# Will this change to a Trainium2 kernel pass its check?

The kernel runs 3 model parts in a row (falcon3, mt5d, qwen306) on the 8 cores of one Trainium2 chip. It is written with Tile and Bass and kept as a source tree under src/, which a build step joins into one file. The check builds it, runs it in the instruction-level simulator with the race detector on, and compares the outputs with a reference. The source before the change passes.

## The change

~~~diff
--- a/src/common/arena.py
+++ b/src/common/arena.py
@@ -6,8 +6,9 @@
 BANK = 2048
 ALIGN = 32
 class Buf:
-    def __init__(self, name, shape, dtype, first, last, rows=P):
+    def __init__(self, name, shape, dtype, first, last, rows=P, inside=None):
         self.name, self.shape, self.dtype, self.first, self.last, self.rows = name, shape, dtype, first, last, rows
+        self.inside = inside
     @property
     def nbytes(self):
         n = mybir.dt.size(self.dtype)
@@ -50,7 +51,8 @@
     def __init__(self, tc, stack, bufs):
         self.bufs = {b.name: b for b in bufs}
         assert len(self.bufs) == len(bufs), "two buffers share a name"
-        self.offsets = pack(bufs)
+        self.offsets = pack([b for b in bufs if not b.inside])
+        self.offsets.update({b.name: self.offsets[b.inside[0]] + b.inside[1] for b in bufs if b.inside})
         self.pool = stack.enter_context(tc.sbuf_pool(name="arena", bufs=1))
         self.psum = stack.enter_context(tc.psum_pool(name="banks", bufs=1))
         self.made, self.count = {}, 0
--- a/src/falcon3/plan.py
+++ b/src/falcon3/plan.py
@@ -11,7 +11,7 @@
     "falcon3_w_up": (None, EVERY),
     "falcon3_w_down": (EVERY, None),
 }
-GU_LAST = ("C2", "C2", "C2", "C2")
+GU_LAST = ("C2", "C2", "C3", "C3")
 def bufs():
     out = [
         Buf("f.x", (2, WIDTH), BF, "in", "qkv"),
@@ -50,8 +50,8 @@
         n = width(i)
         out += [
             Buf(f"f.hid{i}", (HID_CHUNKS, n), BF, "C0" if i else "gu0", "C3" if i else "C2"),
-            Buf(f"f.part{i}", (CHUNKS, n), BF, "C2" if i else "C0", "C4" if i else "C3"),
-            Buf(f"f.parts{i}", (8, 2, n), BF, "C2" if i else "gu2", "C5" if i else "C3"),
+            Buf(f"f.part{i}", (CHUNKS, n), BF, "C2" if i else "C0", "C4" if i else "C2"),
+            Buf(f"f.parts{i}", (8, 2, n), BF, "C2" if i else "gu2", "C5" if i else "C2"),
             Buf(f"f.x2b{i}", (2, n), BF, "C1", "C5"),
             Buf(f"f.x2s{i}", (8, 2, n), BF, "C3" if i else "C1", "end"),
             Buf(f"f.y{i}", (WIDTH,), BF, "C5", "end", rows=n),
--- a/src/mt5d/plan.py
+++ b/src/mt5d/plan.py
@@ -8,13 +8,13 @@
 LATE = "C2"
 GATES = ("C2", "C3", "C4")
 def bufs():
-    out = [Buf(f"m.{w}", (CHUNKS, 128), BF, "C1" if w == "w_cq" else "gu0", "C1" if w in ("w_ck", "w_cv") else "end") for w in HEADS]
+    out = [Buf(f"m.{w}", (CHUNKS, 128), BF, "gu0" if w in HEADS[:3] else "C1", "C1" if w in ("w_ck", "w_cv") else "end") for w in HEADS]
     out += [
-        Buf("m.mem", (SOURCE // 128, 768), BF, "gu0", "C1"),
-        Buf("m.memT", (CHUNKS, SOURCE), BF, "C0", "C1"),
+        Buf("m.mem", (SOURCE // 128, 768), BF, "C1", "C1"),
+        Buf("m.memT", (CHUNKS, SOURCE), BF, "C1", "C1"),
         Buf("m.ckT", (SOURCE,), BF, "C0", "end"),
         Buf("m.cv", (SOURCE // 128, 128), BF, "C0", "end"),
-        Buf("m.w_o", (CHUNKS, 768), BF, "gu0", "end"),
+        Buf("m.w_o", (CHUNKS, 768), BF, "C1", "end"),
         Buf("m.w_co", (CHUNKS, 768), BF, LATE, "end"),
         Buf("m.w_gu", (2, CHUNKS, 256), BF, LATE, "end"),
         Buf("m.w_dn", (HID_CHUNKS, 768), BF, LATE, "end"),
@@ -55,11 +55,12 @@
 def memory(dst, k):
     return [(dst[:], k.ins["mt5d_mem"][:, :].rearrange("(t p) d -> p t d", p=128))]
 def loads():
-    head = {w: Load("C1" if w == "w_cq" else "gu0", f"m.{w}", head_columns(w)) for w in HEADS}
+    head = {w: Load("gu0" if w in HEADS[:3] else "C1", f"m.{w}", head_columns(w)) for w in HEADS}
     return [
-        *(head[w] for w in ("w_k", "w_q", "w_v", "w_ck", "w_cv")),
-        Load("gu0", "m.mem", memory),
-        Load("gu0", "m.w_o", rows("mt5d_w_o")),
+        *(head[w] for w in ("w_k", "w_q", "w_v")),
+        Load("C1", "m.mem", memory),
+        *(head[w] for w in ("w_ck", "w_cv")),
+        Load("C1", "m.w_o", rows("mt5d_w_o")),
         head["w_cq"],
         Load(LATE, "m.w_co", rows("mt5d_w_co")),
         Load(LATE, "m.w_gu", gate_up),
--- a/src/qwen306/attend.py
+++ b/src/qwen306/attend.py
@@ -7,7 +7,7 @@
     s = k.ps_wide(0, [P, keys], F32)
     for lo, hi in ((0, CACHE), (CACHE, keys)):
         for b in range(SEQS):
-            rhs = a["q.kT_past"][:, b, :] if lo == 0 else a["q.qkT"][:, 2, b : b + 1]
+            rhs = a[f"q.kT{b // 2}"][:, b % 2, :] if lo == 0 else a["q.qkT"][:, 2, b : b + 1]
             nc.tensor.matmul(s[:ROWS, lo:hi], lhsT=a["q.qz"][:, b, :], rhs=rhs, start=b == 0, stop=b == SEQS - 1)
     p = attention.softmax(k, s[:ROWS, :], ROWS, keys)
     yield 4.0, 2.0
--- a/src/qwen306/keys.py
+++ b/src/qwen306/keys.py
@@ -3,13 +3,13 @@
 from src.qwen306.config import BLOCKS, SCALE, SEQS
 def turn_cache(k):
     nc, a = k.nc, k.arena
-    for b in range(0, SEQS, 2):
+    for b in range(SEQS // 2):
         ps = k.ps(1, [P, 2, BLOCKS, P], BF)
         for i in range(2):
             for j in range(BLOCKS):
-                nc.tensor.transpose(ps[:, i, j, :], a["q.k_past"][:, b + i, j, :], k.c.ident[:])
-        out = a["q.kT_past"][:, b : b + 2, :].rearrange("p b (j c) -> p b j c", j=BLOCKS)
-        if b % 4:
+                nc.tensor.transpose(ps[:, i, j, :], a[f"q.k{b}"][:, i, j, :], k.c.ident[:])
+        out = a[f"q.kT{b}"][:].rearrange("p b (j c) -> p b j c", j=BLOCKS)
+        if b % 2:
             nc.vector.tensor_copy(out, ps[:])
         else:
             nc.scalar.copy(out, ps[:])
--- a/src/qwen306/plan.py
+++ b/src/qwen306/plan.py
@@ -13,11 +13,14 @@
     "qwen306_w_up": (None, EVERY),
     "qwen306_w_down": (EVERY, None),
 }
+PAIRS = SEQS // 2
+PAIR_BYTES = 2 * CACHE * 2
 def bufs():
     return [
-        Buf("q.k_past", (SEQS, BLOCKS, 128), BF, "C3", "C4"),
+        Buf("q.cache", (PAIRS + 1, 2 * CACHE), BF, "C3", "C5"),
+        *(Buf(f"q.k{i}", (2, BLOCKS, 128), BF, "C3", "C4", inside=("q.cache", PAIR_BYTES * (i + 1))) for i in range(PAIRS)),
+        *(Buf(f"q.kT{i}", (2, CACHE), BF, "C3", "C5", inside=("q.cache", PAIR_BYTES * i)) for i in range(PAIRS)),
         Buf("q.v_past", (SEQS, BLOCKS, 128), BF, "C4", "C5"),
-        Buf("q.kT_past", (SEQS, CACHE), BF, "C3", "C5"),
         Buf("q.w_q", (CHUNKS, 256), BF, "C3", "C4"),
         Buf("q.w_k", (CHUNKS, 128), BF, "C3", "C4"),
         Buf("q.w_v", (CHUNKS, 128), BF, "C3", "C4"),
@@ -50,11 +53,16 @@
         src = k.ins["qwen306_" + name][:, :, :, :].rearrange("b k (p j) e -> p (b k) j e", p=128)
         return [(dst[:, b : b + 8], src[:, b : b + 8]) for b in range(0, SEQS, 8)]
     return pairs
+def key_pair(i):
+    def pairs(dst, k):
+        src = k.ins["qwen306_k_past"][:, :, :, :].rearrange("b k (p j) e -> p (b k) j e", p=128)
+        return [(dst[:], src[:, 2 * i : 2 * i + 2])]
+    return pairs
 def gate_up(dst, k):
     return [(dst[:, i], k.ins[f"qwen306_w_{x}"][:, :].rearrange("(c p) n -> p c n", p=128)) for i, x in enumerate(("gate", "up"))]
 def loads():
     return [
-        Load("C3", "q.k_past", cache("k_past")),
+        *(Load("C3", f"q.k{i}", key_pair(i)) for i in range(PAIRS)),
         Load("C3", "q.w_k", rows("qwen306_w_k")),
         Load("C3", "q.w_q", rows("qwen306_w_q")),
         Load("C3", "q.w_v", rows("qwen306_w_v")),
--- a/src/schedule.py
+++ b/src/schedule.py
@@ -19,7 +19,7 @@
 from src.qwen306 import mlp as q_mlp
 from src.qwen306 import qkv as q_qkv
 LATENCY = 4.0
-SLOW = 10.0
+SLOW = 6.0
 def start(k):
     k.stream.enter("in")
     f_inputs.fetch(k)
@@ -54,13 +54,13 @@
         for n, _ in enumerate(f_mlp.part(k, 0, i, scales)):
             if i == 0 and n == 1:
                 scales[0] = f_wo.scales(k, 0)
-        if i == 2:
+        if i == 1:
             f_wo.project(k, 1)
 def lane_a(k):
     yield from f_down.parts(k, 0)
-    yield "dnA"
     yield 0, SLOW
     yield from f_down.total(k, 0)
+    yield "x2A"
     yield 0, SLOW
 def lane_b(k, scales):
     f_wo.normalise(k, 1)
@@ -107,8 +107,8 @@
     f_down.chain_part(k)
     k.c.make_pairs(k)
     q_keys.tables(k)
-    fill.add(then(m_memory.run(k), ["mem"]), "mem")
-    fill.add(then(lane_a(k), mt5_lane(k, 1)), "dnA", "self1")
+    fill.add(then(lane_a(k), mt5_lane(k, 1)), "x2A", "self1")
+    fill.add(then(late(k, "C1", m_memory.run(k)), ["mem"]), "mem")
     fill.add(then(lane_b(k, scales), mt5_lane(k, 2)), *(f"gu{i}" for i in range(PARTS)), "dnB")
     fill.add(then(late(k, "C3", q_keys.turn_cache(k)), ["keys"]), "keys")
     for lane in range(2):
@@ -125,12 +125,12 @@
     fill.chain(m_project.run(k, 0, a["m.w_o"], a["m.mixes0"], a["m.x0"], a["m.x1T0"], a["m.x1b0"]))
     fill.chain(m_cross.run(k, 0))
     fill.run(LATENCY)
-    fill.until("dnA", "gu0", "gu1", "gu2", "gu3")
+    fill.until("x2A", "gu0", "gu1")
     k.stream.enter("C3")
     fill.chain(m_project.run(k, 0, a["m.w_co"], a["m.cmixes0"], a["m.x1T0"], a["m.x2T0"], a["m.x2b0"]))
     fill.chain(m_mlp.run(k, 0))
     fill.run(LATENCY)
-    fill.until("dnB")
+    fill.until("gu2", "gu3", "dnB")
     k.stream.enter("C4")
     m_output.chain_total(k)
     fill.chain(q_qkv.run(k))
~~~

## Review

The diff places q.k{i} and q.kT{i} inside one q.cache buffer through the new inside argument of Buf in src/common/arena.py. How does Arena pack offsets, create each tile, and does anything there order two tiles that share bytes?

~~~text
$ cat -n src/common/arena.py | sed -n '1,80p'
1	from random import Random
2	from concourse import mybir
3	from src.common.steps import WHEN
4	from src.common.types import P
5	LIMIT = 187 * 1024
6	BANK = 2048
7	ALIGN = 32
8	class Buf:
9	    def __init__(self, name, shape, dtype, first, last, rows=P):
10	        self.name, self.shape, self.dtype, self.first, self.last, self.rows = name, shape, dtype, first, last, rows
11	    @property
12	    def nbytes(self):
13	        n = mybir.dt.size(self.dtype)
14	        for d in self.shape:
15	            n *= d
16	        return -(-n // ALIGN) * ALIGN
17	def place(order):
18	    placed, top = [], 0
19	    for b in order:
20	        lo, hi = WHEN[b.first], WHEN[b.last]
21	        assert lo <= hi, b.name
22	        rivals = sorted((at, at + o.nbytes) for at, o in placed if WHEN[o.first] <= hi and lo <= WHEN[o.last])
23	        at = 0
24	        for start, end in rivals:
25	            if at + b.nbytes <= start:
26	                break
27	            at = max(at, end)
28	        placed.append((at, b))
29	        top = max(top, at + b.nbytes)
30	    return {b.name: at for at, b in placed}, top
31	def pack(bufs):
32	    rng, best = Random(7), (None, 1 << 30)
33	    for i in range(2000):
34	        spread = 0.02 * (i % 50)
35	        order = sorted(bufs, key=lambda b: -b.nbytes * (WHEN[b.last] - WHEN[b.first] + 1) ** (0.5 * (i % 3)) * rng.uniform(1 - spread, 1))
36	        offsets, top = place(order)
37	        if top < best[1]:
38	            best = offsets, top
39	        if top <= LIMIT:
40	            break
41	    assert best[1] <= LIMIT, f"the plan needs {best[1]} bytes a partition"
42	    return best[0]
43	class Ring:
44	    def __init__(self, *banks):
45	        self.banks, self.n = banks, 0
46	    def next(self):
47	        self.n += 1
48	        return self.banks[(self.n - 1) % len(self.banks)]
49	class Arena:
50	    def __init__(self, tc, stack, bufs):
51	        self.bufs = {b.name: b for b in bufs}
52	        assert len(self.bufs) == len(bufs), "two buffers share a name"
53	        self.offsets = pack(bufs)
54	        self.pool = stack.enter_context(tc.sbuf_pool(name="arena", bufs=1))
55	        self.psum = stack.enter_context(tc.psum_pool(name="banks", bufs=1))
56	        self.made, self.count = {}, 0
57	    def __getitem__(self, name):
58	        if name not in self.made:
59	            b = self.bufs[name]
60	            self.made[name] = self.pool.tile([b.rows, *b.shape], b.dtype, name=name.replace(".", "_"), tag=name, offset=self.offsets[name])
61	        return self.made[name]
62	    def bank(self, ring, shape, dtype, banks=1):
63	        i = ring.next() if isinstance(ring, Ring) else ring
64	        self.count += 1
65	        return self.psum.tile(list(shape), dtype, name=f"ps{self.count}", tag=f"bank{i}x{banks}", offset=i * BANK)
~~~

Arena packs by the first and last steps of each Buf (lines 17-42) and makes each tile at its offset on first use (lines 57-61); these lines order no accesses, so that half stays open. From the hunks of src/schedule.py: in what order do the lanes stand, and which names does each mark by yield?

~~~text
$ cat -n src/schedule.py | sed -n '20,99p'
20	from src.qwen306 import qkv as q_qkv
21	LATENCY = 4.0
22	SLOW = 10.0
23	def start(k):
24	    k.stream.enter("in")
25	    f_inputs.fetch(k)
26	    k.c.load_tables(k)
27	    k.stream.enter("qkv")
28	    f_inputs.fetch_own(k)
29	    gains.load(k, "late", k.nc.gpsimd)
30	    gains.build(k, "early")
31	    f_inputs.normalise(k, 0)
32	    f_inputs.tables(k)
33	def falcon_attention(k):
34	    for name in "kq":
35	        f_qkv.turned(k, 0, name)
36	    p0 = f_attend.probabilities(k, 0)
37	    f_qkv.values(k, 0)
38	    f_inputs.normalise(k, 1)
39	    f_attend.mix(k, 0, p0)
40	    k.stream.enter("att")
41	    for name in "kq":
42	        f_qkv.turned(k, 1, name)
43	    f_qkv.values(k, 1)
44	    f_inputs.own_columns(k)
45	    gains.build(k, "late")
46	    f_wo.project(k, 0)
47	    k.stream.enter("wo")
48	    p1 = f_attend.probabilities(k, 1)
49	    f_attend.mix(k, 1, p1)
50	def falcon_mlp(k, scales):
51	    f_wo.normalise(k, 0)
52	    for i in range(PARTS):
53	        k.stream.enter(f"gu{i}")
54	        for n, _ in enumerate(f_mlp.part(k, 0, i, scales)):
55	            if i == 0 and n == 1:
56	                scales[0] = f_wo.scales(k, 0)
57	        if i == 2:
58	            f_wo.project(k, 1)
59	def lane_a(k):
60	    yield from f_down.parts(k, 0)
61	    yield "dnA"
62	    yield 0, SLOW
63	    yield from f_down.total(k, 0)
64	    yield 0, SLOW
65	def lane_b(k, scales):
66	    f_wo.normalise(k, 1)
67	    yield 0, 2.0
68	    scales[1] = f_wo.scales(k, 1)
69	    for i in range(PARTS):
70	        yield from f_mlp.part(k, 1, i, scales)
71	        yield f"gu{i}"
72	    yield 0, 2.0
73	    yield from f_down.parts(k, 1)
74	    yield "dnB"
75	    yield 0, SLOW
76	    yield from f_down.total(k, 1)
77	    yield 0, SLOW
78	def then(*gens):
79	    for g in gens:
80	        yield from g
81	def mt5_lane(k, lane):
82	    a = k.arena
83	    yield from gate(k, GATES[0])
84	    m_memory.clear(k, lane)
85	    yield from m_self.run(k, lane)
86	    yield 0, SLOW
87	    yield f"self{lane}"
88	    yield from gate(k, GATES[1])
89	    yield from m_project.run(k, lane, a["m.w_o"], a[f"m.mixes{lane}"], m_self.source(k, lane), a[f"m.x1T{lane}"], a[f"m.x1b{lane}"])
90	    yield from m_cross.run(k, lane)
91	    yield 0, SLOW
92	    yield from gate(k, GATES[2])
93	    yield from m_project.run(k, lane, a["m.w_co"], a[f"m.cmixes{lane}"], a[f"m.x1T{lane}"], a[f"m.x2T{lane}"], a[f"m.x2b{lane}"])
94	    yield from m_mlp.run(k, lane)
95	    yield 0, SLOW
96	    yield from m_output.total(k, lane)
97	    yield from m_output.write(k, lane)
98	def late(k, step, gen):
99	    yield from gate(k, step)
~~~

Those lines showed the lanes, each marking names by yield, but stopped before the order of until and enter. From lane_a and the hunk at line 107: what is chained and waited for between C0 and C4?

~~~text
$ cat -n src/schedule.py | sed -n '98,165p'
98	def late(k, step, gen):
99	    yield from gate(k, step)
100	    yield from gen
101	def run(k):
102	    a, fill, scales = k.arena, Fill(k), {}
103	    start(k)
104	    falcon_attention(k)
105	    falcon_mlp(k, scales)
106	    k.stream.enter("C0")
107	    f_down.chain_part(k)
108	    k.c.make_pairs(k)
109	    q_keys.tables(k)
110	    fill.add(then(m_memory.run(k), ["mem"]), "mem")
111	    fill.add(then(lane_a(k), mt5_lane(k, 1)), "dnA", "self1")
112	    fill.add(then(lane_b(k, scales), mt5_lane(k, 2)), *(f"gu{i}" for i in range(PARTS)), "dnB")
113	    fill.add(then(late(k, "C3", q_keys.turn_cache(k)), ["keys"]), "keys")
114	    for lane in range(2):
115	        fill.add(late(k, "C6", f_down.output(k, lane)))
116	    fill.add(late(k, "C5", m_output.write(k, 0)))
117	    fill.run(LATENCY)
118	    k.stream.enter("C1")
119	    m_memory.clear(k, 0)
120	    f_down.chain_total(k, a["m.x0"][:])
121	    fill.chain(m_self.run(k, 0))
122	    fill.run(LATENCY)
123	    fill.until("mem")
124	    k.stream.enter("C2")
125	    fill.chain(m_project.run(k, 0, a["m.w_o"], a["m.mixes0"], a["m.x0"], a["m.x1T0"], a["m.x1b0"]))
126	    fill.chain(m_cross.run(k, 0))
127	    fill.run(LATENCY)
128	    fill.until("dnA", "gu0", "gu1", "gu2", "gu3")
129	    k.stream.enter("C3")
130	    fill.chain(m_project.run(k, 0, a["m.w_co"], a["m.cmixes0"], a["m.x1T0"], a["m.x2T0"], a["m.x2b0"]))
131	    fill.chain(m_mlp.run(k, 0))
132	    fill.run(LATENCY)
133	    fill.until("dnB")
134	    k.stream.enter("C4")
135	    m_output.chain_total(k)
136	    fill.chain(q_qkv.run(k))
137	    fill.until("keys")
138	    k.stream.enter("C5")
139	    fill.chain(q_attend.run(k))
140	    fill.run(LATENCY)
141	    k.stream.enter("C6")
142	    fill.chain(q_mlp.hidden(k))
143	    fill.run(LATENCY)
144	    k.stream.enter("C7")
145	    q_mlp.output(k)
146	    fill.finish()
~~~

The printed src/schedule.py lines use gate, fill.until and fill.add, whose bodies are not yet shown. Where in src are gate, until, chain, enter and the WHEN table defined?

~~~text
$ grep -rnE 'def (gate|until|chain|enter|add|run|parts|total|turn_cache|part)\(|WHEN =|STEPS =|EVERY =|GU_LAST' src
src/schedule.py:101:def run(k):
src/qwen306/mlp.py:5:def total(k, parts):
src/qwen306/attend.py:4:def run(k):
src/qwen306/qkv.py:4:def run(k):
src/qwen306/keys.py:4:def turn_cache(k):
src/common/stream.py:12:    def enter(self, step):
src/common/steps.py:1:STEPS = ("in", "qkv", "att", "wo", "gu0", "gu1", "gu2", "gu3", "C0", "C1", "C2", "C3", "C4", "C5", "C6", "C7", "end")
src/common/steps.py:2:WHEN = {s: i for i, s in enumerate(STEPS)}
src/common/fill.py:5:    def add(self, gen, *names):
src/common/fill.py:17:    def run(self, us):
src/common/fill.py:26:    def until(self, *names):
src/common/fill.py:35:    def chain(self, gen):
src/common/fill.py:39:def gate(k, step):
src/common/types.py:9:EVERY = ("core_a", "core_b", "hbm")
src/mt5d/selfattn.py:13:def run(k, lane):
src/mt5d/cross.py:5:def run(k, lane):
src/mt5d/output.py:9:def total(k, lane):
src/mt5d/mlp.py:5:def run(k, lane):
src/mt5d/project.py:3:def run(k, lane, w, gathered, x, out32, out16):
src/mt5d/memory.py:4:def run(k):
src/mt5d/norms.py:4:def run(k, lane, x, key, column=False):
src/falcon3/down.py:17:def parts(k, lane):
src/falcon3/down.py:33:def total(k, lane):
src/falcon3/mlp.py:4:def part(k, lane, i, scales):
src/falcon3/plan.py:14:GU_LAST = ("C2", "C2", "C2", "C2")
src/falcon3/plan.py:37:        out.append(Buf(f"f.gu{i}", (2, CHUNKS, 256), BF, ("in", "att", "wo", "wo")[i], GU_LAST[i]))
src/falcon3/plan.py:47:            Buf(f"f.h{i}", (CHUNKS, n), BF, "C0" if i else "wo", GU_LAST[-1] if i else "gu3"),
~~~

The grep placed gate, until, chain, add and run in src/common/fill.py and the steps in src/common/steps.py, and run() in src/schedule.py lines 117-146 gave the order of waits. Can until, with the new mark x2A and the marks gu0 and gu1, run past a closed gate or miss a mark?

~~~text
$ cat -n src/common/fill.py | sed -n '1,60p'
1	from src.common.steps import WHEN
2	class Fill:
3	    def __init__(self, k):
4	        self.k, self.now, self.threads, self.done, self.held = k, 0.0, [], set(), None
5	    def add(self, gen, *names):
6	        self.threads.append([gen, self.now, set(names)])
7	    def piece(self, thread):
8	        got = next(thread[0], None)
9	        self.held = thread if isinstance(got, tuple) and not got[1] else None
10	        if got is None:
11	            self.threads.remove(thread)
12	        elif isinstance(got, str):
13	            self.done.add(got)
14	        else:
15	            self.now += got[0]
16	            thread[1] = self.now + got[1]
17	    def run(self, us):
18	        end = self.now + us
19	        while self.now < end and self.threads:
20	            ready = [self.held] if self.held else [t for t in self.threads if t[1] <= self.now]
21	            if ready:
22	                self.piece(ready[0])
23	            else:
24	                self.now = min(end, min(t[1] for t in self.threads))
25	        self.now = max(self.now, end)
26	    def until(self, *names):
27	        for name in names:
28	            while name not in self.done:
29	                thread = self.held or next(t for t in self.threads if name in t[2])
30	                self.now = max(self.now, thread[1])
31	                self.piece(thread)
32	    def finish(self):
33	        while self.threads:
34	            self.run(1.0)
35	    def chain(self, gen):
36	        for cost, wait in gen:
37	            self.now += cost
38	            self.run(wait)
39	def gate(k, step):
40	    while WHEN[k.stream.step] < WHEN[step]:
41	        yield 0, 0.5
~~~

The same grep pointed to parts at line 17 and total at line 33 of src/falcon3/down.py, which the lane_a hunk delays or pulls forward. Which tiles and engines do parts and total of lane 0 use?

~~~text
$ cat -n src/falcon3/down.py | sed -n '1,75p'
1	from src.common import dense
2	from src.common.types import ALU, BF, F32, P, X
3	from src.falcon3.config import CHUNKS, FIRST, MLP_LANES, NEXT_CHUNKS, source, width
4	def chain_part(k):
5	    a = k.arena
6	    ps = k.ps(0, [P, NEXT_CHUNKS, FIRST], F32)
7	    hids = [x[:, 0:FIRST] for x in dense.chunks(a["f.hid0"])]
8	    for m in range(NEXT_CHUNKS):
9	        dense.turned(k, ps[:, m, :], a["f.w_dn"], hids, m * P)
10	    k.stream.hold(k.nc.vector.tensor_copy(a["f.partC"][:], ps[:]))
11	    k.ex.gather("f.partsC", "f.partC")
12	def chain_total(k, out):
13	    nc, a = k.nc, k.arena
14	    total = k.temp([P, NEXT_CHUNKS, FIRST], F32, "total")
15	    nc.vector.tensor_reduce(out=total[:], in_=a["f.partsC"][:].rearrange("p r c n -> p c n r"), axis=X, op=ALU.add)
16	    nc.vector.tensor_add(out, total[:], a["f.x1s0"][:, 0:NEXT_CHUNKS, 0:FIRST])
17	def parts(k, lane):
18	    nc, a, n = k.nc, k.arena, width(lane)
19	    hids = dense.chunks(a[f"f.hid{lane}"])
20	    per = 512 // n
21	    for group in range(CHUNKS // per):
22	        ps = k.ps(1, [P, per, n], F32)
23	        for i in range(per):
24	            dense.turned(k, ps[:, i, :], a["f.w_dn"], hids, (per * group + i) * P)
25	            yield n * 0.0048, 0
26	        out = a[f"f.part{lane}"][:, per * group : per * group + per, :]
27	        if group % 2:
28	            nc.vector.tensor_copy(out, ps[:])
29	        else:
30	            nc.scalar.copy(out, ps[:])
31	        yield 0, 0.1
32	    k.ex.scatter(f"f.parts{lane}", f"f.part{lane}")
33	def total(k, lane):
34	    nc, a, n = k.nc, k.arena, width(lane)
35	    src, tokens = source(lane)
36	    ps = k.ps(1, [P, 2, n], F32)
37	    for r in range(8):
38	        nc.tensor.matmul(ps[:], lhsT=k.c.ident[:], rhs=a[f"f.parts{lane}"][:, r], start=r == 0, stop=r == 7)
39	    nc.vector.tensor_add(a[f"f.x2b{lane}"][:], ps[:], a[f"f.x1T{src}"][:, :, tokens])
40	    k.ex.gather(f"f.x2s{lane}", f"f.x2b{lane}")
41	    yield n * 0.0087, 0.1
42	def output(k, lane):
43	    nc, a, n = k.nc, k.arena, width(lane)
44	    lo, hi = MLP_LANES[lane]
45	    x2 = a[f"f.x2s{lane}"][:].rearrange("p r c n -> p (r c) n")
46	    for half in range(2):
47	        ps = k.ps(1, [P, 8, P], BF)
48	        for c in range(8):
49	            nc.tensor.transpose(ps[:n, c, :], x2[:, 8 * half + c, :], k.c.ident[:])
50	        out = a[f"f.y{lane}"][:, 1024 * half : 1024 * half + 1024].rearrange("t (c e) -> t c e", c=8)
51	        if half:
52	            nc.vector.tensor_copy(out, ps[:n])
53	        else:
54	            nc.scalar.copy(out, ps[:n])
55	        yield 0.55, 0.1
56	    nc.sync.dma_start(out=k.outs[0][lo:hi, :], in_=a[f"f.y{lane}"][:])
~~~

The printed grep showed f.gu and f.h using GU_LAST at lines 37 and 47 of src/falcon3/plan.py. Which steps do the loads and buffers of this plan carry, and do f.part0, f.parts0, f.h1 and f.gu outlive their users?

~~~text
$ cat -n src/falcon3/plan.py | sed -n '1,80p'
1	from src.common.arena import Buf
2	from src.common.stream import Load, rows
3	from src.common.types import BF, EVERY, F32
4	from src.falcon3.config import CHUNKS, FIRST, HID_CHUNKS, LANES, MLP_LANES, NEXT, NEXT_CHUNKS, PARTS, WIDTH, width
5	SHARDS = {
6	    "falcon3_w_q": (None, EVERY),
7	    "falcon3_w_k": (None, EVERY[:2]),
8	    "falcon3_w_v": (None, EVERY[:2]),
9	    "falcon3_w_o": (None, EVERY),
10	    "falcon3_w_gate": (None, EVERY),
11	    "falcon3_w_up": (None, EVERY),
12	    "falcon3_w_down": (EVERY, None),
13	}
14	GU_LAST = ("C2", "C2", "C2", "C2")
15	def bufs():
16	    out = [
17	        Buf("f.x", (2, WIDTH), BF, "in", "qkv"),
18	        Buf("f.junk", (WIDTH,), BF, "in", "qkv"),
19	        Buf("f.hT", (CHUNKS, 256), BF, "in", "qkv"),
20	        Buf("f.own", (2, 256), BF, "in", "att"),
21	        Buf("f.ownT", (2, 256), F32, "in", "gu2"),
22	        Buf("f.trig", (2, 2, 128), BF, "in", "in"),
23	        Buf("f.cos", (2, 256), F32, "in", "qkv"),
24	        Buf("f.sin", (2, 2, 256), F32, "in", "qkv"),
25	        Buf("f.w_k", (CHUNKS, 256), BF, "in", "qkv"),
26	        Buf("f.w_q", (CHUNKS, 256), BF, "in", "qkv"),
27	        Buf("f.w_v", (CHUNKS, 256), BF, "in", "qkv"),
28	        Buf("f.w_o", (CHUNKS, 256), BF, "in", "gu2"),
29	        Buf("f.w_dn", (HID_CHUNKS, WIDTH), BF, "wo", "C3"),
30	        Buf("f.kT", (2, 256), BF, "qkv", "att"),
31	        Buf("f.qT", (2, 256), BF, "qkv", "att"),
32	        Buf("f.v", (2, 256), BF, "qkv", "att"),
33	        Buf("f.partC", (NEXT_CHUNKS, FIRST), BF, "C0", "C1"),
34	        Buf("f.partsC", (8, NEXT_CHUNKS, FIRST), BF, "in", "C1"),
35	    ]
36	    for i in range(PARTS):
37	        out.append(Buf(f"f.gu{i}", (2, CHUNKS, 256), BF, ("in", "att", "wo", "wo")[i], GU_LAST[i]))
38	    for i, (lo, hi) in enumerate(LANES):
39	        n = hi - lo
40	        out += [
41	            Buf(f"f.mix{i}", (2, n), BF, "att", "wo"),
42	            Buf(f"f.mixes{i}", (CHUNKS, n), BF, "in", "gu2" if i else "wo"),
43	            Buf(f"f.x1T{i}", (2, n), F32, "wo", "C5"),
44	            Buf(f"f.x1b{i}", (2, n), BF, "wo", "C3" if i else "gu1"),
45	            Buf(f"f.x1s{i}", (CHUNKS, n), BF, "in", "C1"),
46	            Buf(f"f.sq{i}", (CHUNKS, n), BF, "C0" if i else "wo", "C1" if i else "gu2"),
47	            Buf(f"f.h{i}", (CHUNKS, n), BF, "C0" if i else "wo", GU_LAST[-1] if i else "gu3"),
48	        ]
49	    for i in range(len(MLP_LANES)):
50	        n = width(i)
51	        out += [
52	            Buf(f"f.hid{i}", (HID_CHUNKS, n), BF, "C0" if i else "gu0", "C3" if i else "C2"),
53	            Buf(f"f.part{i}", (CHUNKS, n), BF, "C2" if i else "C0", "C4" if i else "C3"),
54	            Buf(f"f.parts{i}", (8, 2, n), BF, "C2" if i else "gu2", "C5" if i else "C3"),
55	            Buf(f"f.x2b{i}", (2, n), BF, "C1", "C5"),
56	            Buf(f"f.x2s{i}", (8, 2, n), BF, "C3" if i else "C1", "end"),
57	            Buf(f"f.y{i}", (WIDTH,), BF, "C5", "end", rows=n),
58	        ]
59	    return out
60	def gate_up(part):
61	    def pairs(dst, k):
62	        cols = slice(part * 256, part * 256 + 256)
63	        views = [k.ins[f"falcon3_w_{x}"][:, :].rearrange("(c p) n -> p c n", p=128)[:, :, cols] for x in ("gate", "up")]
64	        return [(dst[:, i], v) for i, v in enumerate(views)]
65	    return pairs
66	def loads():
67	    out = [
68	        Load("qkv", "f.w_k", rows("falcon3_w_k")),
69	        Load("qkv", "f.w_q", rows("falcon3_w_q")),
70	        Load("qkv", "f.w_v", rows("falcon3_w_v")),
71	        Load("qkv", "f.w_o", rows("falcon3_w_o")),
72	    ]
73	    out += [Load(step, f"f.gu{i}", gate_up(i)) for i, step in enumerate(("qkv", "att", "wo", "wo"))]
74	    out.append(Load("wo", "f.w_dn", rows("falcon3_w_down", cols=(0, NEXT))))
75	    return out + [Load("C1", "f.w_dn", rows("falcon3_w_down", cols=(NEXT, WIDTH)))]
~~~

src/falcon3/plan.py lines 74-75 load f.w_dn twice, columns 0 to NEXT at wo and NEXT to WIDTH at C1, while parts (down.py lines 17-32) has no gate. From k.stream.enter and Load: when is a C1 load issued, on which queue, and what orders it with earlier readers?

~~~text
$ cat -n src/common/stream.py | sed -n '1,60p'
1	from concourse import mybir
2	from src.common.steps import STEPS
3	class Load:
4	    def __init__(self, step, buf, pairs, queue="sync"):
5	        self.step, self.buf, self.pairs, self.queue = step, buf, pairs, queue
6	class Stream:
7	    def __init__(self, k, loads):
8	        self.k, self.step, self.held = k, STEPS[0], None
9	        self.by_step = {s: [] for s in STEPS}
10	        for load in loads:
11	            self.by_step[load.step].append(load)
12	    def enter(self, step):
13	        self.step = step
14	        for load in self.by_step[step]:
15	            for dst, src in load.pairs(self.k.arena[load.buf], self.k):
16	                dma = getattr(self.k.nc, load.queue).dma_start(out=dst, in_=src)
17	                if self.held is not None and load.queue == "sync":
18	                    info = mybir.DependencyInfo(mybir.DependencyClass.Sync, mybir.DependencyReason.DATA)
19	                    self.k.tc.add_manual_dep(dma.ins, self.held.ins.name, info, reason="a send goes first")
20	                    self.held = None
21	    def hold(self, ready):
22	        self.held = ready
23	def rows(name, chunks=None, cols=None):
24	    def pairs(dst, k):
25	        src = k.ins[name][:, :].rearrange("(c p) n -> p c n", p=128)
26	        if chunks is not None:
27	            src = src[:, chunks[0] : chunks[1], :]
28	        if cols is not None:
29	            src, out = src[:, :, cols[0] : cols[1]], dst[:, :, cols[0] : cols[1]]
30	            return [(out, src)]
31	        return [(dst, src)]
32	    return pairs
~~~

parts yields n*0.0048 per chunk and fill.run advances by it, so the first column past NEXT matters. What values do FIRST, NEXT, NEXT_CHUNKS, WIDTH, CHUNKS, LANES, MLP_LANES and width have in falcon3?

~~~text
$ grep -rnE . src/falcon3/config.py
1:LANES = ((0, 128), (128, 256))
2:MLP_LANES = ((0, 128), (128, 256))
3:TOKENS = 256
4:WIDTH = 2048
5:CHUNKS = WIDTH // 128
6:HEAD = 256
7:OWN = 256
8:HID = 1024
9:HID_CHUNKS = HID // 128
10:PARTS = 4
11:NEXT = 768
12:NEXT_CHUNKS = NEXT // 128
13:FIRST = 16
14:SCALE = 0.0625
15:def source(lane):
16:    lo, hi = MLP_LANES[lane]
17:    return lo // 128, slice(lo % 128, lo % 128 + hi - lo)
18:def width(lane):
19:    return MLP_LANES[lane][1] - MLP_LANES[lane][0]
~~~

enter issues each load at its step; n is 128 and NEXT is 768, so chunk index 6 is the first past it. From parts: do dense.turned and dense.chunks read columns m*P to m*P+P of f.w_dn, and is there a guard?

~~~text
$ grep -rnE . src/common/dense.py
1:def turned(k, ps, w, xs, col, start=True, stop=True, width=128):
2:    last = len(xs) - 1
3:    for c, x in enumerate(xs):
4:        k.nc.tensor.matmul(ps, lhsT=w[:, c, col : col + width], rhs=x, start=start and c == 0, stop=stop and c == last)
5:def straight(k, ps, w, xs, lo, hi, start=True, stop=True):
6:    last = len(xs) - 1
7:    for c, x in enumerate(xs):
8:        k.nc.tensor.matmul(ps, lhsT=x, rhs=w[:, c, lo:hi], start=start and c == 0, stop=stop and c == last)
9:def chunks(x):
10:    return [x[:, c, :] for c in range(x.shape[1])]
~~~

The old order puts m_memory.run ahead of lane_a during C0, lines 110-111 of src/schedule.py. How much time do its yields cost, so did it keep parts below chunk index 6 before C1, and which buffers does it read?

~~~text
$ grep -rnE . src/mt5d/memory.py
1:from src.common import dense
2:from src.common.types import BF, F32, P
3:from src.mt5d.config import BLOCKS, CHUNKS
4:def run(k):
5:    nc, a = k.nc, k.arena
6:    mem, memT = a["m.mem"], a["m.memT"]
7:    for t in range(len(BLOCKS)):
8:        ps = k.ps(1, [P, CHUNKS, P], BF)
9:        for c in range(CHUNKS):
10:            nc.tensor.transpose(ps[:, c, :], mem[:, t, c * P : c * P + P], k.c.ident[:])
11:        out = memT[:, :, t * P : t * P + P]
12:        if t % 2:
13:            nc.vector.tensor_copy(out, ps[:])
14:        else:
15:            nc.scalar.copy(out, ps[:])
16:        yield 0.4, 0.1
17:    for lo, hi in ((0, 512), (512, 640)):
18:        ps = k.ps(1, [P, hi - lo], F32)
19:        dense.turned(k, ps[:], a["m.w_ck"], dense.chunks(memT[:, :, lo:hi]), 0)
20:        nc.scalar.copy(a["m.ckT"][:, lo:hi], ps[:])
21:        yield (hi - lo) * 0.003, 0.1
22:    for group in ((0, 1, 2, 3), (4,)):
23:        ps = k.ps(1, [P, len(group), P], F32)
24:        for i, t in enumerate(group):
25:            dense.straight(k, ps[:, i, :], a["m.w_cv"], dense.chunks(memT[:, :, t * P : t * P + P]), 0, P)
26:            yield 0.4, 0
27:        nc.vector.tensor_copy(a["m.cv"][:, group[0] : group[-1] + 1, :], ps[:])
28:        yield 0, 0.1
29:def clear(k, *lanes):
30:    for lane in lanes:
31:        for name in ("q", "cq"):
32:            k.nc.gpsimd.memset(k.arena[f"m.{name}{lane}"][:], 0.0)
~~~

parts ends in k.ex.scatter and total calls k.ex.gather; both come after the gather of f.partsC, which chain_part issues before the fill threads run, with or without the change. Where are scatter and gather defined, and which semaphores and counts do they use?

~~~text
$ grep -rnE 'def |sem|wait|\.inc|held|queue|gpsimd|nc\.' src/common/exchange.py
5:    def __init__(self, k):
8:    def send(self, to, out, mine, alone=False, **pattern):
10:        nc.gpsimd.remote_dma_broadcast_einops(out, mine, remote_sem=arrived.sem, **pattern)
11:        nc.gpsimd.remote_wait_inc(arrived, ARRIVALS, acquire=[self.k.arena[to][:]], data_deps_only=not alone)
12:    def gather(self, to, what, mine=None, alone=False):
15:    def scatter(self, to, what):
17:def merge(ap):
19:def flat(tile):
~~~

src/common/dense.py line 4 reads columns m*P to m*P+128 with no guard; the old memory pieces that ran in C0 cost 0.4, so chunk index 5 reached 4.4864 and chunk index 6 came past C0. src/common/exchange.py has one send with ARRIVALS, but its semaphore sharing was not opened, so that hazard stays open, as does Tile's ordering of the q.cache overlap. Does the changed kernel read unloaded f.w_dn?

## Verdict

1. The change puts lane_a first among the fill threads and gates m_memory.run at C1. f_down.parts (src/falcon3/down.py 17-32) has no gate. src/falcon3/plan.py 74-75 load f.w_dn columns 0-767 at wo and 768-2047 at C1; Stream.enter issues the latter after the C0 fill.run(4.0), schedule.py 117-118.
2. Before: memory took 0.4, four chunks of 128*0.0048 = 0.6144 reached 2.8576, memory again 3.2576, chunk indices 4 and 5 reached 3.872 and 4.4864. The run ended before index 6, which starts at column 768. Only this timing guarded it.
3. Now: four chunks reach 2.4576, the copy waits until 2.5576, the gated threads and lane_b cost 0, indices 4 and 5 reach 3.172 and 3.7864. As 3.7864 < 4.0 (fill.py 19), index 6 is emitted in C0. dense.py 4 reads columns 768-895 of f.w_dn before their load is emitted. No wait can supply these bytes. This fires.
4. q.cache: key pair i lies at slot i+1, kT i at slot i, so kT i overwrites pair i-1 after its transposes in program order; Tile's ordering of overlapping tiles was not read. Open, likely ordered.
5. The moved scatter and gather: semaphore sharing between sends was not read. Open, lighter.
6. f.part0 and f.parts0 end at C2: until("x2A") stands before enter("C3"), lines 128-129. gu2, gu3 and f.h1 extend to C3 and are awaited before C4. Closed.

Forecast: bad read.

## The check

~~~text
tile_stack_falcon3_mt5d_qwen306.py: 39 modules, 1370 lines
E   concourse.bass_interp.WorkerFailure: Worker process crashed during simulation: 1 (exit code 1), 2 (exit code 1), 3 (exit code 1), 4 (exit code 1), 5 (exit code 1), 6 (exit code 1), 7 (exit code 1), 8 (exit code 1)
E   Worker 1 raised RuntimeError: Attempt to read data for sbuf tensor f_w_dn_518 (id: 60) accessed memory that's potentially conflicting with
E     - f_w_v_138 (debug: Some(OpDebugInfo(OpDebugInfoData { op_name: None, tensorizer_id: None, filename: Some("tile_stack_falcon3_mt5d_qwen306.py"), lineno: Some(79), bass_funcname: Some("common_arena__Arena.__getitem__"), kernel_name: Some("test_tile_stack_falcon3_mt5d_qwen306:timed_kernel"), 
E    [len(self.mem_ids) = 331]
E   caused by RuntimeError: in instruction I-4416: OpDebugInfo(OpDebugInfoData { op_name: None, tensorizer_id: None, filename: Some("tile_stack_falcon3_mt5d_qwen306.py"), lineno: Some(464), bass_funcname: Some("common_dense__turned"), kernel_name: Some("test_tile_stack_falcon3_mt5d_qwen306:timed_kernel"), 
E   (The other workers' errors are in this exception's `raised`, and on stderr.)
1 failed
~~~

## Finding the cause

The run did read f.w_dn before its C1 load: the message names f_w_dn_518 against f_w_v_138 in common_dense turned. The printed lane_b calls f_wo.normalise and f_wo.scales, and f.x1s1 and f.sq1 end at C1. Which tiles do normalise and scales read, and does either yield?

~~~text
$ grep -rnE . src/falcon3/wo.py
1:from src.common import dense, gains, norm
2:from src.common.types import ACT, F32, P
3:from src.falcon3.config import CHUNKS, LANES, WIDTH
4:def project(k, lane):
5:    nc, a = k.nc, k.arena
6:    lo, hi = LANES[lane]
7:    ps = k.ps(lane, [P, 2, hi - lo], F32)
8:    for c in range(2):
9:        dense.turned(k, ps[:, c, :], a["f.w_o"], dense.chunks(a[f"f.mixes{lane}"]), c * P)
10:    own = a["f.ownT"][:, :, lo:hi]
11:    k.stream.hold(nc.vector.tensor_add(a[f"f.x1b{lane}"][:], ps[:], own))
12:    k.ex.gather(f"f.x1s{lane}", f"f.x1b{lane}", alone=lane == 0)
13:    nc.vector.tensor_add(a[f"f.x1T{lane}"][:], ps[:], own)
14:def normalise(k, lane):
15:    nc, a = k.nc, k.arena
16:    x, gain = a[f"f.x1s{lane}"], gains.columns(k, "falcon3_g_m")
17:    nc.scalar.activation(out=a[f"f.sq{lane}"][:], in_=x[:], func=ACT.Square)
18:    for c in range(CHUNKS):
19:        nc.vector.tensor_scalar_mul(a[f"f.h{lane}"][:, c, :], x[:, c, :], gain[:, c : c + 1])
20:def scales(k, lane):
21:    return norm.wide(k, lane, dense.chunks(k.arena[f"f.sq{lane}"]), WIDTH, f"f{lane}", bufs=1)
~~~

A cure by a gate moves lane_a pieces into C1, which line 121 of src/schedule.py fills around m_self.run. What costs and waits does m_self.run yield, so is there room for lane_b to reach scales within C1?

~~~text
$ grep -rnE . src/mt5d/selfattn.py
1:from src.common import dense
2:from src.common.types import ACT, BF, F32, P
3:from src.falcon3.config import MLP_LANES
4:from src.mt5d import heads, norms
5:from src.mt5d.config import LANES, ring, size
6:def source(k, lane):
7:    if lane == 0:
8:        return k.arena["m.x0"][:]
9:    lo, hi = LANES[lane]
10:    i, first = next((i, a) for i, (a, b) in enumerate(MLP_LANES) if a <= lo and hi <= b)
11:    x = k.arena[f"f.x2s{i}"][:, 0:3].rearrange("p r c n -> p (r c) n")
12:    return x[:, :, lo - first : hi - first]
13:def run(k, lane):
14:    nc, a, bank = k.nc, k.arena, ring(lane)
15:    lo, hi = LANES[lane]
16:    n = size(lane)
17:    xs, wide, r = norms.run(k, lane, source(k, lane), "mt5d_g_a", column=lane > 0)
18:    ps_k, ps_q = k.ps(bank, [P, n], F32), k.ps(bank, [P, n], F32)
19:    dense.turned(k, ps_k[:], a["m.w_k"], xs, 0)
20:    dense.turned(k, ps_q[:], a["m.w_q"], xs, 0)
21:    nc.vector.tensor_mul(a["m.kT"][:, lo:hi], ps_k[:], wide[:])
22:    heads.pad(k, a[f"m.q{lane}"], ps_q, n, wide)
23:    if r is None:
24:        ps = k.ps(bank, [P, n], F32)
25:        dense.turned(k, ps[:], a["m.w_v"], xs, 0)
26:        vT = k.temp([P, n], BF, "vT")
27:        nc.vector.tensor_mul(vT[:], ps[:], wide[:])
28:        yield n * 0.01 + 0.3, 1.5
29:        ps = k.ps(bank, [P, P], BF)
30:        nc.tensor.transpose(ps[:n, :], vT[:], k.c.ident[:])
31:        nc.scalar.copy(a["m.v"][:n, lane, :], ps[:n, :])
32:    else:
33:        ps = k.ps(bank, [P, 128], F32)
34:        dense.straight(k, ps[:n, :], a["m.w_v"], xs, 0, 128)
35:        nc.scalar.activation(out=a["m.v"][:n, lane, :], in_=ps[:n, :], func=ACT.Copy, scale=r[:n, 0:1])
36:        yield n * 0.01 + 0.3, 1.5
37:    blocks = LANES[: lane + 1]
38:    vs = [a["m.v"][: b[1] - b[0], i, :] for i, b in enumerate(blocks)]
39:    yield from heads.mixes(k, lane, a[f"m.mix{lane}"], a[f"m.q{lane}"], a["m.kT"], vs, blocks, hi, lo)
40:    k.ex.gather(f"m.mixes{lane}", f"m.mix{lane}")
~~~

The printed stream.hold in chain_part makes the next sync load depend on the tensor_copy into f.partC. Which tiles does each piece of f_mlp.part read, and what does it cost, given that lane_b also runs it between C0 and C3?

~~~text
$ grep -rnE . src/falcon3/mlp.py
1:from src.common import dense, gated
2:from src.common.types import F32, P
3:from src.falcon3.config import source, width
4:def part(k, lane, i, scales):
5:    a, n = k.arena, width(lane)
6:    src, tokens = source(lane)
7:    ps = k.ps(min(lane, 1), [P, 4, n], F32)
8:    xs = [x[:, tokens] for x in dense.chunks(a[f"f.h{src}"])]
9:    for g in range(2):
10:        for j in range(2):
11:            dense.turned(k, ps[:, 2 * g + j, :], a[f"f.gu{i}"][:, g], xs, j * P)
12:            yield n * 0.0094, 0
13:    gated.silu(k, a[f"f.hid{lane}"][:, 2 * i : 2 * i + 2, :], ps[:], scales[src][:, tokens], 2, n)
14:    yield 0, 0.1
~~~

The arena and the loads of the falcon3 plan are known, but those of src/mt5d/plan.py only from the diff. At which steps do the buffers used by m_self.run and m_memory.run begin and end?

~~~text
$ grep -rnE . src/mt5d/plan.py
1:import concourse.bass as bass
2:from src.common.arena import Buf
3:from src.common.stream import Load, rows
4:from src.common.types import BF, EVERY, F32
5:from src.mt5d.config import CHUNKS, HID_CHUNKS, LANES, SOURCE, TOKENS
6:HEADS = ("w_k", "w_q", "w_v", "w_ck", "w_cv", "w_cq")
7:SHARDS = {"mt5d_w_gate": (None, EVERY), "mt5d_w_up": (None, EVERY), "mt5d_w_down": (EVERY, None)}
8:LATE = "C2"
9:GATES = ("C2", "C3", "C4")
10:def bufs():
11:    out = [Buf(f"m.{w}", (CHUNKS, 128), BF, "gu0" if w in HEADS[:3] else "C1", "C1" if w in ("w_ck", "w_cv") else "end") for w in HEADS]
12:    out += [
13:        Buf("m.mem", (SOURCE // 128, 768), BF, "C1", "C1"),
14:        Buf("m.memT", (CHUNKS, SOURCE), BF, "C1", "C1"),
15:        Buf("m.ckT", (SOURCE,), BF, "C0", "end"),
16:        Buf("m.cv", (SOURCE // 128, 128), BF, "C0", "end"),
17:        Buf("m.w_o", (CHUNKS, 768), BF, "C1", "end"),
18:        Buf("m.w_co", (CHUNKS, 768), BF, LATE, "end"),
19:        Buf("m.w_gu", (2, CHUNKS, 256), BF, LATE, "end"),
20:        Buf("m.w_dn", (HID_CHUNKS, 768), BF, LATE, "end"),
21:        Buf("m.kT", (TOKENS,), BF, "C1", "end"),
22:        Buf("m.v", (len(LANES), 128), BF, "C1", "end"),
23:        Buf("m.x0", (CHUNKS, 16), BF, "C1", "C2"),
24:    ]
25:    for i, (lo, hi) in enumerate(LANES):
26:        n = hi - lo
27:        one, two, three, last = ("C1", "C2", "C3", "C4") if i == 0 else (*GATES, "end")
28:        out += [
29:            Buf(f"m.sq{i}", (CHUNKS, n), BF, one, last),
30:            Buf(f"m.xg{i}", (CHUNKS, n), BF, one, last),
31:            Buf(f"m.q{i}", (2, n), BF, one, last),
32:            Buf(f"m.cq{i}", (2, n), BF, one, last),
33:            Buf(f"m.mix{i}", (n,), BF, one, last),
34:            Buf(f"m.mixes{i}", (8, n), BF, "in" if i == 0 else "C1", last),
35:            Buf(f"m.x1T{i}", (CHUNKS, n), F32, two, last),
36:            Buf(f"m.x1b{i}", (CHUNKS, n), BF, two, last),
37:            Buf(f"m.cmix{i}", (n,), BF, two, last),
38:            Buf(f"m.cmixes{i}", (8, n), BF, "in" if i == 0 else "C2", last),
39:            Buf(f"m.x2T{i}", (CHUNKS, n), F32, three, last),
40:            Buf(f"m.x2b{i}", (CHUNKS, n), BF, three, last),
(68 lines in all)
~~~

normalise and scales do not yield and read f.x1s1 and f.sq1, which end at C1; lane_b therefore must reach scales in C1. m_self.run yields 1.5 of wait plus what heads.mixes gives. What costs and waits do the yields in src/mt5d hold?

~~~text
$ grep -rnE 'yield|def |return' src/mt5d
src/mt5d/selfattn.py:6:def source(k, lane):
src/mt5d/selfattn.py:8:        return k.arena["m.x0"][:]
src/mt5d/selfattn.py:12:    return x[:, :, lo - first : hi - first]
src/mt5d/selfattn.py:13:def run(k, lane):
src/mt5d/selfattn.py:28:        yield n * 0.01 + 0.3, 1.5
src/mt5d/selfattn.py:36:        yield n * 0.01 + 0.3, 1.5
src/mt5d/selfattn.py:39:    yield from heads.mixes(k, lane, a[f"m.mix{lane}"], a[f"m.q{lane}"], a["m.kT"], vs, blocks, hi, lo)
src/mt5d/cross.py:5:def run(k, lane):
src/mt5d/cross.py:11:    yield 0.4 + n * 0.003, 1.5
src/mt5d/cross.py:13:    yield from heads.mixes(k, lane, a[f"m.cmix{lane}"], a[f"m.cq{lane}"], a["m.ckT"], vs, BLOCKS, SOURCE, None)
src/mt5d/config.py:10:def size(lane):
src/mt5d/config.py:11:    return LANES[lane][1] - LANES[lane][0]
src/mt5d/config.py:12:def ring(lane):
src/mt5d/config.py:13:    return min(lane, 1)
src/mt5d/config.py:14:def groups(lane):
src/mt5d/config.py:15:    return ((0, 1),) if 2 * size(lane) <= 128 else ((0,), (1,))
src/mt5d/config.py:16:def chunk_groups(lane):
src/mt5d/config.py:18:    return tuple((c, c + per) for c in range(0, CHUNKS, per))
src/mt5d/output.py:3:def chain_total(k):
src/mt5d/output.py:9:def total(k, lane):
src/mt5d/output.py:16:        yield 0.1 + (c1 - c0) * n * 0.004, 0.5
src/mt5d/output.py:17:def write(k, lane):
src/mt5d/output.py:26:    yield 0.4, 0.1
src/mt5d/mlp.py:5:def run(k, lane):
src/mt5d/mlp.py:12:        yield 0.3 + n * 0.005, 0
src/mt5d/mlp.py:14:    yield 0, 3.0
src/mt5d/mlp.py:20:        yield 0.1 + n * 0.0015, 0.1
src/mt5d/project.py:3:def run(k, lane, w, gathered, x, out32, out16):
src/mt5d/project.py:11:            yield 0.15 + n * 0.0025, 0
src/mt5d/project.py:14:        yield 0, 0.1
src/mt5d/plan.py:10:def bufs():
src/mt5d/plan.py:47:    return out
src/mt5d/plan.py:48:def head_columns(name):
src/mt5d/plan.py:49:    def pairs(dst, k):
src/mt5d/plan.py:51:        return [(dst[:], src[:, :, bass.ds(k.head_pair * 128, 128)])]
src/mt5d/plan.py:52:    return pairs
src/mt5d/plan.py:53:def gate_up(dst, k):
src/mt5d/plan.py:54:    return [(dst[:, i], k.ins[f"mt5d_w_{x}"][:, :].rearrange("(c p) n -> p c n", p=128)) for i, x in enumerate(("gate", "up"))]
src/mt5d/plan.py:55:def memory(dst, k):
src/mt5d/plan.py:56:    return [(dst[:], k.ins["mt5d_mem"][:, :].rearrange("(t p) d -> p t d", p=128))]
(55 lines in all)
~~~

The failing lines name f_w_dn_518 and print no column or step; the timing puts the read of columns past NEXT in C0. Which other places in src read or load f.w_dn, or use hold, on whose instruction the next sync load depends?

~~~text
$ grep -rnE 'f\.w_dn|stream\.hold|"C0"' src
src/schedule.py:106:    k.stream.enter("C0")
src/common/steps.py:1:STEPS = ("in", "qkv", "att", "wo", "gu0", "gu1", "gu2", "gu3", "C0", "C1", "C2", "C3", "C4", "C5", "C6", "C7", "end")
src/mt5d/mlp.py:22:        k.stream.hold(ready)
src/mt5d/plan.py:15:        Buf("m.ckT", (SOURCE,), BF, "C0", "end"),
src/mt5d/plan.py:16:        Buf("m.cv", (SOURCE // 128, 128), BF, "C0", "end"),
src/mt5d/heads.py:33:            k.stream.hold(ready)
src/falcon3/down.py:9:        dense.turned(k, ps[:, m, :], a["f.w_dn"], hids, m * P)
src/falcon3/down.py:10:    k.stream.hold(k.nc.vector.tensor_copy(a["f.partC"][:], ps[:]))
src/falcon3/down.py:24:            dense.turned(k, ps[:, i, :], a["f.w_dn"], hids, (per * group + i) * P)
src/falcon3/plan.py:29:        Buf("f.w_dn", (HID_CHUNKS, WIDTH), BF, "wo", "C3"),
src/falcon3/plan.py:33:        Buf("f.partC", (NEXT_CHUNKS, FIRST), BF, "C0", "C1"),
src/falcon3/plan.py:46:            Buf(f"f.sq{i}", (CHUNKS, n), BF, "C0" if i else "wo", "C1" if i else "gu2"),
src/falcon3/plan.py:47:            Buf(f"f.h{i}", (CHUNKS, n), BF, "C0" if i else "wo", GU_LAST[-1] if i else "gu3"),
src/falcon3/plan.py:52:            Buf(f"f.hid{i}", (HID_CHUNKS, n), BF, "C0" if i else "gu0", "C3" if i else "C2"),
src/falcon3/plan.py:53:            Buf(f"f.part{i}", (CHUNKS, n), BF, "C2" if i else "C0", "C4" if i else "C2"),
src/falcon3/plan.py:74:    out.append(Load("wo", "f.w_dn", rows("falcon3_w_down", cols=(0, NEXT))))
src/falcon3/plan.py:75:    return out + [Load("C1", "f.w_dn", rows("falcon3_w_down", cols=(NEXT, WIDTH)))]
src/falcon3/attend.py:18:    k.stream.hold(k.nc.scalar.copy(a[f"f.mix{lane}"][:], ps[:]))
src/falcon3/wo.py:11:    k.stream.hold(nc.vector.tensor_add(a[f"f.x1b{lane}"][:], ps[:], own))
~~~

The complete list shows parts and chain_part as the readers of f.w_dn, and a hold in src/mt5d/heads.py line 33. The yields of heads.mixes were cut off. What cost and wait do they give, so how long does C1 last for lane_b's scales?

~~~text
$ cat -n src/mt5d/heads.py | sed -n '1,45p'
1	from src.common import attention
2	from src.common.types import ALU, F32, P
3	from src.mt5d.config import SCALE, groups, ring, size
4	def pad(k, out, ps, n, wide):
5	    for h in range(2):
6	        rows = slice(64 * h, 64 * h + 64)
7	        k.nc.vector.scalar_tensor_tensor(out=out[rows, h, :], in0=ps[rows, :], scalar=SCALE, in1=wide[rows, :], op0=ALU.mult, op1=ALU.mult)
8	def mixes(k, lane, out, q, kT, vs, blocks, keys, own):
9	    nc, n, bank = k.nc, size(lane), ring(lane)
10	    for heads in groups(lane):
11	        rows = len(heads) * n
12	        qs = q[:, heads[0] : heads[-1] + 1, :]
13	        qs = qs.rearrange("p h n -> p (h n)")
14	        s = k.ps_wide(bank, [P, keys], F32) if keys > 512 else k.ps(bank, [P, keys], F32)
15	        for lo in range(0, keys, 512):
16	            hi = min(lo + 512, keys)
17	            attention.scores(k, s[:rows, lo:hi], [qs], [kT[:, lo:hi]], stop=own is None)
18	        if own is not None:
19	            attention.mask(k, s[:rows, own:keys], len(heads), n)
20	        p = attention.softmax(k, s[:rows, :], rows, keys)
21	        yield 0.2 + keys * 0.0006, 1.6 + keys * 0.002
22	        pt = attention.turn(k, bank, p, rows, blocks)
23	        yield 0.06 * len(blocks), 0.8
24	        ps = k.ps(bank, [P, rows], F32)
25	        attention.mix(k, ps[:], vs, pt, blocks)
26	        for i, h in enumerate(heads):
27	            part = slice(64 * h, 64 * h + 64)
28	            if i:
29	                ready = nc.scalar.copy(out[part, :], ps[part, i * n : i * n + n])
30	            else:
31	                nc.vector.tensor_copy(out[part, :], ps[part, i * n : i * n + n])
32	        if lane == 0:
33	            k.stream.hold(ready)
34	        yield 0.06 * len(blocks), 0.1
~~~

m_self.run calls norms.run without yield from, so it adds no time to C1, and lane 0 has the sizes of src/mt5d/config.py. What are LANES there, so is the cost of line 28 or 36 small, and which groups does heads.mixes run?

~~~text
$ cat -n src/mt5d/config.py | sed -n '1,20p'
1	LANES = ((0, 16), (16, 128), (128, 192))
2	TOKENS = 192
3	WIDTH = 768
4	CHUNKS = WIDTH // 128
5	SOURCE = 640
6	BLOCKS = tuple((i * 128, i * 128 + 128) for i in range(SOURCE // 128))
7	SLOTS = (0, 2, 3, 4, 6, 7)
8	SCALE = 0.125
9	HID_CHUNKS = 2
10	def size(lane):
11	    return LANES[lane][1] - LANES[lane][0]
12	def ring(lane):
13	    return min(lane, 1)
14	def groups(lane):
15	    return ((0, 1),) if 2 * size(lane) <= 128 else ((0,), (1,))
16	def chunk_groups(lane):
17	    per = CHUNKS if CHUNKS * size(lane) <= 512 else CHUNKS // 2
18	    return tuple((c, c + per) for c in range(0, CHUNKS, per))
~~~

m_self.run gives 0.46+1.5, 0.2096+1.632, 0.06+0.8 and 0.06+0.1, then line 122 of src/schedule.py adds 4.0. Issuing the load at C0 leaves lane_a early, and lane_b reaches scales at about 11.92. Does the kernel pass with the columns past NEXT loaded at C0?

The message names f_w_dn_518, read by common_dense turned on bytes last written through f_w_v_138. src/falcon3/plan.py line 75 issues columns 768-2047 of f.w_dn at C1. The hunk of src/schedule.py at line 107 adds lane_a first and gates memory at C1, so fill.run(LATENCY) in C0 starts parts at 0. With 0.6144 per chunk the first group ends at 2.4576, its copy waits until 2.5576, and indices 4 and 5 end at 3.172 and 3.7864. Since 3.7864 is below 4.0, index 6 (columns 768-895) is emitted before enter("C1"). Before the change the memory pieces moved it past C0. Loading these columns at C0 puts the write ahead of each piece of parts.

~~~diff
--- a/src/falcon3/plan.py
+++ b/src/falcon3/plan.py
@@ -72,5 +72,5 @@
     ]
     out += [Load(step, f"f.gu{i}", gate_up(i)) for i, step in enumerate(("qkv", "att", "wo", "wo"))]
     out.append(Load("wo", "f.w_dn", rows("falcon3_w_down", cols=(0, NEXT))))
-    return out + [Load("C1", "f.w_dn", rows("falcon3_w_down", cols=(NEXT, WIDTH)))]
+    return out + [Load("C0", "f.w_dn", rows("falcon3_w_down", cols=(NEXT, WIDTH)))]
 
~~~

The f_w_dn read error should disappear, because the load now comes before the fill threads start. The kernel likely passes; what remains open is Tile's ordering of the q.cache slots and the semaphores of the moved exchange.

~~~text
tile_stack_falcon3_mt5d_qwen306.py: 39 modules, 1370 lines
Relative error of output 0 in the simulator: 4.922e-03
Relative error of output 1 in the simulator: 7.880e-03
Relative error of output 2 in the simulator: 7.826e-03
1 passed
~~~

## Why

In src/schedule.py the change adds lane_a as the first fill thread and gates m_memory.run at C1. By the yields of src/falcon3/down.py, chunk index 6 of parts then starts at 3.7864, inside the 4.0 of fill.run(LATENCY) in C0. It reads f.w_dn from column 768, while src/falcon3/plan.py line 75 loaded columns 768 to 2047 at C1. The failed run named f_w_dn_518 in common_dense turned, against f_w_v_138; it printed no column. The run with that load at C0, the patch's one difference, passed. The runs do not separate the new thread order from the gate on memory. In these runs, the kernel passed where the load of these columns was emitted before the piece of parts that reads them, and failed where that piece was emitted first.

Read before the verdict: src/common/arena.py:1-80, src/schedule.py:20-99, src/schedule.py:98-165, src/common/fill.py:1-60, src/falcon3/down.py:1-75, src/falcon3/plan.py:1-80, src/common/stream.py:1-60.
